# Will this change to a Trainium2 kernel pass its check?

The kernel runs 4 model parts in a row (eva02, gmlpl, whispd, pythia410) on the 8 cores of one Trainium2 chip. It is written with Tile and Bass and kept as a source tree under src/, which a build step joins into one file. The check builds it, runs it in the instruction-level simulator with the race detector on, and compares the outputs with a reference. The source before the change passes.

## The change

~~~diff
--- a/src/common/kit.py
+++ b/src/common/kit.py
@@ -13,10 +13,13 @@
     fill: object = None
     ropes: object = None
     mem: object = None
+    gates: dict = field(default_factory=dict)
     vecs: dict = field(default_factory=dict)
     @property
     def nc(self):
         return self.tc.nc
+    def gate(self, stage, ins):
+        self.gates.setdefault(stage, ins)
     def buf(self, name):
         return self.arena.get(name)
 
--- a/src/common/matmul.py
+++ b/src/common/matmul.py
@@ -1,8 +1,10 @@
 from src.common.dims import ACT, ALU
 def chain(kit, out, pairs, tile_position=None, start=True, stop=True):
-    pairs = list(pairs)
+    pairs, first = list(pairs), None
     for i, (lhsT, rhs) in enumerate(pairs):
-        kit.nc.tensor.matmul(out, lhsT, rhs, start=start and i == 0, stop=stop and i == len(pairs) - 1, tile_position=tile_position)
+        ins = kit.nc.tensor.matmul(out, lhsT, rhs, start=start and i == 0, stop=stop and i == len(pairs) - 1, tile_position=tile_position)
+        first = first or ins
+    return first
 def copy_out(kit, engine, out, ps):
     if engine == "act":
         kit.nc.scalar.copy(out, ps)
--- a/src/common/reduce.py
+++ b/src/common/reduce.py
@@ -4,6 +4,5 @@
 def add_up(kit, ps, every, turn, biases, ones):
     nc = kit.nc
     terms = [(turn, every[:, r, :]) for r in range(CORES)] + [(ones, b) for b in biases]
-    for i, (lhsT, rhs) in enumerate(terms):
-        nc.tensor.matmul(ps, lhsT, rhs, start=i == 0, stop=i == len(terms) - 1)
+    return [nc.tensor.matmul(ps, lhsT, rhs, start=i == 0, stop=i == len(terms) - 1) for i, (lhsT, rhs) in enumerate(terms)][0]
 
--- a/src/common/tokens.py
+++ b/src/common/tokens.py
@@ -6,15 +6,9 @@
     def one(i, at):
         lhsT, rhs, first, last = terms[i]
         base = LOW * (i % 2)
-        nc.tensor.matmul(ps[base : base + own, at], lhsT, rhs[:, at], start=first, stop=last, tile_position=(0, base), skip_group_check=True)
-    if halves_last:
-        for at in cols:
-            for i in range(len(terms)):
-                one(i, at)
-    else:
-        for i in range(len(terms)):
-            for at in cols:
-                one(i, at)
+        return nc.tensor.matmul(ps[base : base + own, at], lhsT, rhs[:, at], start=first, stop=last, tile_position=(0, base), skip_group_check=True)
+    order = [(i, at) for at in cols for i in range(len(terms))] if halves_last else [(i, at) for i in range(len(terms)) for at in cols]
+    return [one(i, at) for i, at in order][0]
 def added(kit, out, x, ps, own, tmp, cols):
     for at in cols:
         kit.nc.vector.tensor_tensor(out=tmp[:own, at], in0=x[:, at], in1=ps[:own, at], op=ALU.add)
--- a/src/eva02/down.py
+++ b/src/eva02/down.py
@@ -14,7 +14,8 @@
         raw, hg = kit.buf(f"eva02.hidall.{x}#{t}"), kit.buf(f"eva02.hg.{x}#{t}")
         nc.vector.tensor_tensor(out=hg[:], in0=raw[:, :, :own], in1=gains[:, :, t].unsqueeze(2).to_broadcast([HP, CORES, own]), op=ALU.mult)
         for r in range(CORES):
-            nc.tensor.matmul(gram[:], raw[:, r, :own], raw[:, r, :], start=t == 0 and r == 0, stop=t == HT - 1 and r == CORES - 1)
+            ins = nc.tensor.matmul(gram[:], raw[:, r, :own], raw[:, r, :], start=t == 0 and r == 0, stop=t == HT - 1 and r == CORES - 1)
+            kit.gate(f"e.down.{x}", ins)
         yield Work(0.5)
         if t == HT - 1:
             mv = statistics(kit, gram, own)
--- a/src/eva02/mix.py
+++ b/src/eva02/mix.py
@@ -9,7 +9,8 @@
     mixall, wo, x1, n2, h2T = kit.buf(f"eva02.mixall.{x}"), kit.buf("eva02.wo"), *(kit.buf(f"eva02.{n}.{x}") for n in ("xb", "n2", "h2T"))
     yield Wait(3.0)
     ps = kit.arena.bank(bank, [128, D], FP32, "wo")
-    tokens.products(kit, ps, own, HALVES, ((mixall[:, r, :], wo[:, r, :], r < 2, r >= CORES - 2) for r in range(CORES)), halves_last=True)
+    first = tokens.products(kit, ps, own, HALVES, ((mixall[:, r, :], wo[:, r, :], r < 2, r >= CORES - 2) for r in range(CORES)), halves_last=True)
+    kit.gate(f"e.mix.{x}", first)
     yield Work(2.2)
     tokens.added(kit, x1[:], x1[:], ps, own, x1, HALVES)
     mv = norm.row_stats(kit, x1[:], own, D, EPS)
--- a/src/eva02/mlp.py
+++ b/src/eva02/mlp.py
@@ -14,7 +14,8 @@
         for half in range(2):
             for i, ps in enumerate((gate, up)):
                 out = ps[:].rearrange("p (r j) -> p r j", j=own)
-                chain(kit, out, ((w[i][:, 4 * half + c, cols], h2[half][:, :, c, :]) for c in range(CH // 2)), start=half == 0, stop=half == 1)
+                first = chain(kit, out, ((w[i][:, 4 * half + c, cols], h2[half][:, :, c, :]) for c in range(CH // 2)), start=half == 0, stop=half == 1)
+                kit.gate(f"e.mlp.{x}", first)
                 yield Work(4 * n / 1950)
         sg = sgs.take()
         nc.scalar.activation(sg[:], gate[:], ACT.Silu, bias=kit.vecs["eva02.b_gate"][:, t : t + 1])
--- a/src/gmlpl/gate.py
+++ b/src/gmlpl/gate.py
@@ -26,7 +26,8 @@
         out = ps[m][:, t0 - part.t0 :] if i >= part.source and part.t0 else ps[m][:]
         cols = slice(t0 if i >= part.source and part.t0 else part.t0, part.t0 + n)
         lhsT = kit.buf(f"gmlpl.vn.{i}")[:rows, 128 * m : 128 * m + 128]
-        nc.tensor.matmul(out, lhsT, wT[:rows, i, cols], start=i == 0, stop=True, skip_group_check=True)
+        ins = nc.tensor.matmul(out, lhsT, wT[:rows, i, cols], start=i == 0, stop=True, skip_group_check=True)
+        kit.gate(f"g.gate.{x}", ins)
     def gate(m):
         at = slice(part.t0, part.t0 + n)
         nc.vector.scalar_tensor_tensor(out=side[:], in0=ps[m][:], scalar=kit.vecs["gmlpl.g_s"][:, m : m + 1], in1=term[:, m, at], op0=ALU.mult, op1=ALU.add)
--- a/src/gmlpl/inproj.py
+++ b/src/gmlpl/inproj.py
@@ -22,7 +22,8 @@
     yield Wait(4.0)
     for i, (s0, rows) in enumerate(sources):
         ps, at = banks.take([rows, CHANNELS], FP32, "v"), s0 - part.t0
-        chain(kit, ps[:], [(ROWS.ones(kit, rows), kit.vecs["gmlpl.b_v"])] + [(flat[:, c, at : at + rows], wv[:, c, :]) for c in range(CH)])
+        first = chain(kit, ps[:], [(ROWS.ones(kit, rows), kit.vecs["gmlpl.b_v"])] + [(flat[:, c, at : at + rows], wv[:, c, :]) for c in range(CH)])
+        kit.gate(f"g.in.{x}", first)
         nc.scalar.activation(vg[:rows, i, :], ps[:], ACT.Gelu_apprx_tanh)
         nc.vector.bn_stats(out=stats[:rows, i, :], in_=vg[:rows, i, :])
         yield Work(1.4)
--- a/src/gmlpl/out.py
+++ b/src/gmlpl/out.py
@@ -27,7 +27,8 @@
     total = kit.buf(f"gmlpl.sum.{o}")
     ps = kit.arena.bank(bank, [out.rows, SLICE], FP32, "gsum")
     ident, ones = kit.consts.ident[: out.rows, : out.rows], ROWS.ones(kit, out.rows)
-    reduce.add_up(kit, ps[:], kit.buf(f"gmlpl.partall.{o}"), ident, [kit.vecs["gmlpl.b_out"]], ones)
+    first = reduce.add_up(kit, ps[:], kit.buf(f"gmlpl.partall.{o}"), ident, [kit.vecs["gmlpl.b_out"]], ones)
+    kit.gate(f"g.out.{o}", first)
     copy_out(kit, "act", total[:], ps[:])
     yield Work(0.7)
 
--- a/src/schedule.py
+++ b/src/schedule.py
@@ -93,53 +93,55 @@
     kit.stream.pump("eva02.wup")
     vectors(kit)
     BLOCKS.turn(kit, 7)
-    kit.stream.pump("eva02.wdown#5")
     rest = {"r.attend": e_attend.run(kit, pr), "r.mix": e_mix.run(kit, pr, 4, 6, 2)}
     rest |= {"r.mlp": e_mlp.run(kit, pr, Banks(kit.arena, 4, 4), 6.0), "r.down": e_down.run(kit, pr, 4, 6, 4.0)}
     fill.add("rest", *(marked(*item) for item in rest.items()))
     fill.chain(e_attend.run(kit, pb))
     enter(kit, "e.mix")
     fill.chain(e_mix.run(kit, pb, 0, 2, 2))
+    kit.stream.pump("eva02.wdown#1", kit.gates["e.mix.b"])
     enter(kit, "e.mlp")
-    kit.stream.pump("gmlpl.wpos")
-    g_prep.lower(kit)
     fill.add("terms", e_terms.run(kit, 6, 7))
     fill.chain(e_mlp.run(kit, pb, Banks(kit.arena, 0, 4), 4.0))
+    kit.stream.pump("gmlpl.wpos", kit.gates["e.mlp.b"])
+    g_prep.lower(kit)
     fill.add("spatial", g_prep.turn(kit, Banks(kit.arena, 6, 2)), g_prep.terms(kit, Banks(kit.arena, 6, 2)))
     fill.finish("terms")
     enter(kit, "e.down")
-    fill.chain(e_down.run(kit, pb, 0, 2, 3.0))
+    fill.chain(e_down.run(kit, pb, 0, 2, 1.0))
+    w_prep.send_memory(kit)
     kit.wires.gather(y0[:, 0:64, :], kit.buf("eva02.y.b")[:], "R p f -> S R p f")
     fill.add("mask", w_prep.causal(kit, 6))
     fill.finish("spatial")
     fill.reach("r.attend")
     enter(kit, "g.in")
     g_plan.COLS.widen(kit)
-    kit.stream.pump("gmlpl.wu")
+    kit.stream.pump("gmlpl.wu", kit.gates["e.down.b"])
     fill.chain(g_inproj.gather(kit, Banks(kit.arena, 2, 2)))
     fill.chain(g_inproj.side_half(kit, gb, Banks(kit.arena, 0, 2), g_config.SOURCES[:2]))
     fill.chain(g_inproj.gate_half(kit, gb, Banks(kit.arena, 2, 2)))
     fill.reach("r.mix")
     enter(kit, "g.gate")
-    kit.stream.pump("whispd.wcv")
+    kit.stream.pump("whispd.wcv", kit.gates["g.in.b"])
     fill.chain(g_gate.run(kit, gb, 0, 0.5, True))
     fill.reach("r.mlp")
     enter(kit, "g.out")
     g_prep.picks(kit)
     w_plan.COLS.widen(kit)
-    kit.stream.pump("whispd.wcq")
+    kit.stream.pump("whispd.wcq", kit.gates["g.gate.b"])
     fill.chain(g_out.run(kit, g_config.ODD, 0, 3.5))
     kit.wires.gather(kit.buf("whispd.x")[:].rearrange("p (r f) -> p r f", f=g_config.SLICE), kit.buf("gmlpl.sum.odd")[:], "R p f -> S p R f")
     fill.finish("rest")
     enter(kit, "w.self")
     w_prep.compact(kit)
     fill.add("source", w_prep.source(kit, 6))
-    kit.stream.pump("whispd.wdown")
+    kit.stream.pump("whispd.wo2", kit.gates["g.out.odd"])
     kit.consts.turned_rows(kit)
     fill.finish("mask")
     kit.wires.gather(y0[:, 64:80, :], kit.buf("eva02.y.r")[:], "R p f -> S R p f")
     fill.chain(w_self.run(kit))
     fill.finish("source")
+    kit.stream.pump("whispd.wdown", kit.gates["w.heads.q"])
     fill.add("gmlp", g_inproj.side_half(kit, gc, Banks(kit.arena, 6, 2), g_config.SOURCES[2:]), g_inproj.gate_half(kit, gc, Banks(kit.arena, 6, 2)), g_gate.run(kit, gc, 6, 3.0, False), *(g_out.run(kit, o, 6, 4.0) for o in g_config.OTHERS))
     results.split_rows(kit, kit.outs[0], y0, [(row, 0, 8, j0, n) for part, base in ((pb, 0), (pr, 64)) for row, n, j in part.pieces for j0 in [base + j]])
     enter(kit, "w.cross")
--- a/src/whispd/common.py
+++ b/src/whispd/common.py
@@ -21,7 +21,8 @@
         for i in range(2):
             at = slot(kit, i)
             lhsT, rhs = (w[:, c, at], hT[:, c, :]) if c < CH else (bias[:, at], HEAD_ROWS.ones(kit, N))
-            nc.tensor.matmul(ps[HD * i : HD * i + HD, :], lhsT, rhs, start=c == 0, stop=c == CH, skip_group_check=True)
+            ins = nc.tensor.matmul(ps[HD * i : HD * i + HD, :], lhsT, rhs, start=c == 0, stop=c == CH, skip_group_check=True)
+            kit.gate("w.heads." + name, ins)
     copy_out(kit, engine, out[:], ps[:])
 def divided(kit, mixT, out, sums):
     inv = kit.buf("whispd.inv")
@@ -35,6 +36,7 @@
     for j in range(CORES // 2):
         for lhsT, rhs in ((every[:, 2 * j, :], w[:, j, :]), (every[:HD, 2 * j + 1, :], w2[:, j, :])):
             for at in COLS:
-                nc.tensor.matmul(ps[:, at], lhsT, rhs[:, at], start=False, stop=j == CORES // 2 - 1 and lhsT.shape[0] == HD)
+                ins = nc.tensor.matmul(ps[:, at], lhsT, rhs[:, at], start=False, stop=j == CORES // 2 - 1 and lhsT.shape[0] == HD)
+                kit.gate(f"w.proj.{bias.offset}", ins)
     nc.vector.tensor_tensor(out=out, in0=x, in1=ps[:, :D], op=ALU.add)
 
--- a/src/whispd/plan.py
+++ b/src/whispd/plan.py
@@ -21,7 +21,7 @@
     heads = [("w" + n, (P, CH, TRIO), BF16, "g.in" if n in ("ck", "cv") else "g.out", "w.self" if n in ("ck", "cv") else "w.self" if n in "qkv" else "w.cross") for n in ("q", "k", "v", "cq", "ck", "cv")]
     one = heads + [
         ("mem", (96, 2, D), BF16, "boot", "e.attend"),
-        ("memT", (P, CH, PART), BF16, "boot", "e.mix"),
+        ("memT", (P, CH, PART), BF16, "boot", "e.down"),
         ("wcv2", (P, CH, P), BF16, "w.self", "w.self"),
         ("bcv2", (1, P), BF16, "w.self", "w.self"),
         ("ckT", (P, MEM), BF16, "w.self", "w.cross"),
--- a/src/whispd/prep.py
+++ b/src/whispd/prep.py
@@ -14,7 +14,8 @@
             kit.nc.tensor.transpose(ps[:, c, :], mem[:, half, c::CH], kit.consts.ident[:96, :96])
         copy_out(kit, "act" if half else "dve", memT[:, :, 96 * half : 96 * half + 96], ps[:])
         yield Work(0.9)
-    kit.wires.gather(kit.mem[:, :, :, :], memT[:], "R p c m -> S R p c m")
+def send_memory(kit):
+    kit.wires.gather(kit.mem[:, :, :, :], kit.buf("whispd.memT")[:], "R p c m -> S R p c m")
 def compact(kit):
     for i in range(2):
         at, to = common.slot(kit, i), slice(HD * i, HD * i + HD)
~~~

## Review

The change moves several stream pumps in src/schedule.py, gives them a gate instruction, and lets whispd.memT live until e.down. What does src/schedule.py hold in its first 80 lines?

~~~text
$ cat -n src/schedule.py | sed -n '1,80p'
1	from contextlib import ExitStack
2	from src.common import arena, consts, exchange, results, warm
3	from src.common.arena import Banks, Ring
4	from src.common.dims import BF16, CORES
5	from src.common.interleave import Fillers, marked
6	from src.common.kit import Kit
7	from src.common.stream import Stream
8	from src.common.vectors import Rows
9	from src.eva02 import attend as e_attend
10	from src.eva02 import boot as e_boot
11	from src.eva02 import config as e_config
12	from src.eva02 import down as e_down
13	from src.eva02 import load as e_load
14	from src.eva02 import mix as e_mix
15	from src.eva02 import mlp as e_mlp
16	from src.eva02 import plan as e_plan
17	from src.eva02 import qkv as e_qkv
18	from src.eva02 import terms as e_terms
19	from src.gmlpl import config as g_config
20	from src.gmlpl import gate as g_gate
21	from src.gmlpl import inproj as g_inproj
22	from src.gmlpl import load as g_load
23	from src.gmlpl import out as g_out
24	from src.gmlpl import plan as g_plan
25	from src.gmlpl import prep as g_prep
26	from src.pythia410 import attend as p_attend
27	from src.pythia410 import load as p_load
28	from src.pythia410 import out as p_out
29	from src.pythia410 import plan as p_plan
30	from src.pythia410 import prep as p_prep
31	from src.pythia410 import qkv as p_qkv
32	from src.vectors import BLOCKS
33	from src.whispd import cross_attn as w_cross
34	from src.whispd import load as w_load
35	from src.whispd import mlp as w_mlp
36	from src.whispd import plan as w_plan
37	from src.whispd import prep as w_prep
38	from src.whispd import self_attn as w_self
39	STAGES = (
40	    "boot", "e.qkv", "e.attend", "e.mix", "e.mlp", "e.down", "g.in", "g.gate", "g.out",
41	    "w.self", "w.cross", "w.mlp", "p.attend", "p.out", "end",
42	)
43	def run(tc, ins, outs):
44	    landing = e_plan.landing() + g_plan.landing() + w_plan.landing() + p_plan.landing()
45	    bufs = consts.plan("boot", "end") + Rows.plan() + BLOCKS.plan() + landing + e_plan.bufs() + g_plan.bufs() + w_plan.bufs() + p_plan.bufs()
46	    with ExitStack() as stack:
47	        plan = stack.enter_context(arena.opened(tc, bufs, STAGES))
48	        small = stack.enter_context(tc.tile_pool(name="small", bufs=6))
49	        kit = Kit(tc, ins, outs, plan, small, pid=tc.nc.partition_id(), fill=Fillers())
50	        kit.stream = Stream(kit)
51	        kit.fill.idle = lambda us: warm.idle(kit, us)
52	        y0 = tc.nc.dram_tensor("y0_all", [CORES, 80, e_config.D], BF16)
53	        y1 = tc.nc.dram_tensor("y1_all", [416, CORES, g_config.SLICE], BF16)
54	        kit.mem = tc.nc.dram_tensor("mem_all", [CORES, 128, 6, 192], BF16)
55	        dsts = [kit.buf(b.name)[:] for b in landing] + [y0[:, :, :], y1[:, :, :], kit.mem[:, :, :, :]]
56	        kit.wires = stack.enter_context(exchange.opened(tc, dsts, 48))
57	        stack.enter_context(tc.manual_schedule())
58	        begin(kit)
59	        layers(kit, y0, y1)
60	def enter(kit, stage):
61	    kit.arena.now = stage
62	def begin(kit):
63	    kit.consts = consts.Consts(kit)
64	    kit.consts.warm(kit)
65	    warm.idle(kit, 5.0)
66	    e_load.first(kit)
67	    w_load.memory(kit)
68	    kit.nc.gpsimd.memset(kit.buf("vec.rows")[:], 0.0)
69	    kit.stream.now(kit.nc.sync, ["vec.rows"], BLOCKS.moves(kit))
70	    e_load.owned(kit)
71	    for load in (e_load.stream, g_load.stream, w_load.stream, p_load.stream):
72	        load(kit)
73	def vectors(kit):
74	    sp, load = kit.nc.sync, kit.stream.now
75	    load(sp, ["rows"], [*e_plan.ROWS.moves(kit), *g_plan.ROWS.moves(kit), *w_plan.HEAD_ROWS.moves(kit), *w_plan.ROWS.moves(kit), *p_plan.ROWS.moves(kit)])
76	    load(sp, ["gmlpl.cols"], g_plan.COLS.moves(kit))
77	    load(sp, ["whispd.cols"], w_plan.COLS.moves(kit))
78	    load(sp, ["pythia410.cols"], p_plan.COLS.moves(kit))
79	    load(sp, ["pythia410.angle"], p_load.angles(kit))
80	def layers(kit, y0, y1):
~~~

Stream from src.common.stream serves each pump, and the diff gives pump a second argument. Does pump in src/common/stream.py accept a gate, and how does it make loads wait?

~~~text
$ cat -n src/common/stream.py | sed -n '1,80p'
1	from concourse import mybir
2	TURNS = 20
3	class Stream:
4	    def __init__(self, kit):
5	        self.kit, self.loads, self.count = kit, [], 0
6	        self.sems = [kit.tc.alloc_semaphore(f"load{i}") for i in range(TURNS)]
7	    def now(self, engine, names, moves):
8	        kit, sem = self.kit, self.sems[self.count % TURNS]
9	        self.count += 1
10	        tiles, moves = [kit.buf(n) for n in names], list(moves)
11	        with kit.tc.tile_critical(name=f"load_{self.count}", done={(sem, 16 * len(moves)): tiles}):
12	            with kit.nc.allow_non_contiguous_dma(reason="a few values a partition"):
13	                for dst, src in moves:
14	                    engine.dma_start(out=dst, in_=src).then_inc(sem, 16)
15	    def add(self, name, moves):
16	        self.loads.append((name, moves))
17	    def pump(self, last, gate=None):
18	        assert any(name == last for name, _ in self.loads), last
19	        if gate is not None:
20	            nop, dep = self.kit.nc.sync.nop(), mybir.DependencyInfo(mybir.DependencyClass.Sync, mybir.DependencyReason.DATA)
21	            self.kit.tc.add_manual_dep(nop.ins, gate.ins.name, dep, reason="weights beside compute")
22	        while self.loads:
23	            name, moves = self.loads.pop(0)
24	            self.now(self.kit.nc.sync, [name], moves())
25	            if name == last:
26	                return
~~~

The gate in src/common/stream.py lines 17 to 26 puts a nop with a manual dependency on the sync engine, before loads that rotate over 20 semaphores. Hazards now open: a sync queue that blocks behind a gate, a reader emitted before its load, a reused load semaphore. Fillers run pieces between the chains, so a filler may be emitted before a pump that now comes later. How do chain, add, finish and reach in src/common/interleave.py order these pieces?

~~~text
$ cat -n src/common/interleave.py | sed -n '1,80p'
1	from dataclasses import dataclass, field
2	class Work(float):
3	    pass
4	class Wait(float):
5	    pass
6	class Mark(str):
7	    pass
8	def marked(name, steps):
9	    yield from steps
10	    yield Mark(name)
11	@dataclass
12	class Filler:
13	    name: str
14	    steps: object
15	    ready: float = 0.0
16	@dataclass
17	class Fillers:
18	    now: float = 0.0
19	    queue: list = field(default_factory=list)
20	    open: object = None
21	    marks: set = field(default_factory=set)
22	    idle: object = None
23	    def add(self, name, *stages):
24	        self.queue.append(Filler(name, (what for steps in stages for what in steps), self.now))
25	    def step(self):
26	        f = self.open
27	        try:
28	            what = next(f.steps)
29	        except StopIteration:
30	            self.queue.remove(f)
31	            self.open = None
32	            return
33	        if isinstance(what, Mark):
34	            self.marks.add(what)
35	        elif isinstance(what, Wait):
36	            f.ready, self.open = self.now + what, None
37	        else:
38	            self.now += what
39	    def reach(self, mark):
40	        while mark not in self.marks:
41	            if self.open is None:
42	                self.open = next((f for f in self.queue if f.ready <= self.now), None)
43	            if self.open is None:
44	                self.now = min(f.ready for f in self.queue)
45	                continue
46	            self.step()
47	    def spend(self, us):
48	        end = self.now + us
49	        while self.now < end:
50	            if self.open is None:
51	                self.open = next((f for f in self.queue if f.ready <= self.now), None)
52	            if self.open is None:
53	                until = min([end, *(f.ready for f in self.queue)])
54	                self.idle(until - self.now)
55	                self.now = until
56	                continue
57	            self.step()
58	    def finish(self, *names):
59	        while left := [f for f in self.queue if f.name in names]:
60	            if self.open is None:
61	                self.open = left[0]
62	            self.step()
63	    def chain(self, steps):
64	        for what in steps:
65	            if isinstance(what, Wait):
66	                self.spend(what)
67	            else:
68	                self.now += what
~~~

Those lines showed fillers stepping only when a chain yields Wait or when finish or reach is called. The pump in the mlp stage now follows the terms filler. The pump names the last load, so the order of registration decides what each pump issues. In which order does src/eva02/load.py register its weights?

~~~text
$ cat -n src/eva02/load.py | sed -n '1,60p'
1	from concourse import bass
2	from src.eva02.config import CH, D, HP, HT, KT, PARTS
3	from src.eva02.plan import COLS, FIRST
4	def first(kit):
5	    sp, act, ins, load = kit.nc.sync, kit.nc.scalar, kit.ins, kit.stream.now
6	    cs = kit.buf("eva02.cs")
7	    for i in range(KT):
8	        load(sp, [f"eva02.x#{i}"], [(kit.buf(f"eva02.x#{i}")[:], ins["eva02_x"][128 * i : 128 * i + 128, :])])
9	    kit.consts.load(kit, act)
10	    load(act, ["eva02.cs"], [(cs[:, :, 32 * i : 32 * i + 32], ins[f"eva02_{key}"].rearrange("(t p) f -> p t f", p=128)) for i, key in enumerate(("cos", "sin"))])
11	    for key in "kvq":
12	        load(act, ["eva02.w" + key], [(kit.buf("eva02.w" + key)[:], ins[f"eva02_w_{key}"].rearrange("(p c) n -> p c n", c=CH))])
13	    load(sp, ["eva02.first.cols"], FIRST.moves(kit))
14	    row = kit.buf("eva02.bqkv")
15	    load(sp, ["eva02.bqkv"], [(row[:, i, :], ins["eva02_b_" + n].rearrange("(o n) -> o n", o=1)) for i, n in enumerate("qkv")])
16	def owned(kit):
17	    sp, ins, load = kit.nc.sync, kit.ins, kit.stream.now
18	    for part in PARTS:
19	        xo = kit.buf(f"eva02.xo.{part.name}")
20	        load(sp, [f"eva02.xo.{part.name}"], [(xo[row : row + n, :], ins["eva02_x"][bass.ds(kit.pid * n + t0, n), :]) for t0, n, row in part.pieces])
21	    load(sp, ["eva02.bo"], [(kit.buf("eva02.bo")[:], ins["eva02_b_o"].rearrange("(o n) -> o n", o=1).to_broadcast([64, D]))])
22	    load(sp, ["eva02.cols"], COLS.moves(kit))
23	def stream(kit):
24	    def whole(name, src):
25	        kit.stream.add(name, lambda: [(kit.buf(name)[:], src)])
26	    ins = kit.ins
27	    whole("eva02.wo", ins["eva02_w_o"].rearrange("(k p) n -> p k n", p=128))
28	    for key in ("gate", "up"):
29	        whole("eva02.w" + key, ins[f"eva02_w_{key}"].rearrange("(p c) n -> p c n", c=CH))
30	    src = ins["eva02_w_down"].rearrange("(r t p) n -> p t r n", t=HT, p=HP)
31	    for k in range(2 * HT):
32	        whole(f"eva02.wdown#{k}", src[:, k // 2, 4 * (k % 2) : 4 * (k % 2) + 4, :])
~~~

The order is eva02.wo, wgate, wup, then wdown#0 up to 2*HT-1, so the new pump to wdown#1 leaves later blocks for the pump to gmlpl.wpos. The terms filler runs inside e_mlp.run of part b, before the pump to gmlpl.wpos has been emitted in the new order. Which tiles does src/eva02/terms.py read, and does it touch a wdown block?

~~~text
$ cat -n src/eva02/terms.py | sed -n '1,60p'
1	from concourse import bass
2	from src.common.dims import ALU, FP32, P
3	from src.common.interleave import Wait, Work
4	from src.eva02.config import D, HCH, HT
5	from src.vectors import BLOCKS
6	HALVES = (slice(0, 512), slice(512, D))
7	ROWS = 64
8	def run(kit, bank, spread_bank):
9	    nc = kit.nc
10	    w = [kit.buf(f"eva02.wdown#{i}") for i in range(6)]
11	    own, two, every = (kit.buf("eva02." + n) for n in ("own12", "two12", "all12"))
12	    at = BLOCKS.at["eva02.g_hid"][0]
13	    gb = kit.buf("vec.cols16")[:112, at : at + 2 * HCH]
14	    ps = kit.arena.bank(bank, [2, P], FP32, "s12")
15	    for k in range(HCH):
16	        r, t = k // HT, k % HT
17	        nc.tensor.matmul(ps[:], gb[:, k::HCH], w[2 * t + r // 4][:, r % 4, bass.ds(kit.pid * P, P)], start=k == 0, stop=k == HCH - 1)
18	    nc.vector.tensor_copy(two[:, 0, :], ps[:])
19	    nc.vector.tensor_tensor(out=own[:], in0=ps[:], in1=two[:, 0, :], op=ALU.subtract)
20	    nc.vector.tensor_copy(two[:, 1, :], own[:])
21	    kit.wires.gather(every[:], two[:], "R p i f -> S p i R f")
22	    yield Work(2.0)
23	    yield Wait(4.0)
24	    sums = [every[:, i].rearrange("p r f -> p (r f)") for i in range(2)]
25	    for i, out in enumerate((kit.buf("eva02.s1"), kit.buf("eva02.s2"))):
26	        pick = kit.consts.ident[0:2, i : i + 1].to_broadcast([2, ROWS])
27	        for at in HALVES:
28	            ps = kit.arena.bank(spread_bank, [ROWS, 512], FP32, "spread")
29	            nc.tensor.matmul(ps[:], pick, sums[0][:, at], start=True, stop=False)
30	            nc.tensor.matmul(ps[:], pick, sums[1][:, at], start=False, stop=i == 0)
31	            if i == 1:
32	                nc.tensor.matmul(ps[:], kit.consts.ones[0:1, :ROWS], kit.vecs["eva02.b_down"][0:1, at], start=False, stop=True)
33	            nc.scalar.copy(out[:, at], ps[:])
34	            yield Work(0.7)
~~~

In src/eva02/terms.py lines 10 and 17 the terms filler reads all blocks wdown#0 to wdown#5 in its first piece, before any yield; in the new order blocks from #2 on are issued only after e_mlp.run of part b. Where does src/eva02/mlp.py yield Wait, so that terms may be stepped before the pump?

~~~text
$ cat -n src/eva02/mlp.py | sed -n '1,50p'
1	from src.common.arena import Banks, Ring
2	from src.common.dims import ACT, ALU, FP32
3	from src.common.interleave import Wait, Work
4	from src.common.matmul import chain
5	from src.eva02.config import CH, HP, HT
6	def run(kit, part, banks, wait):
7	    nc, x, own, n = kit.nc, part.name, part.own, part.n
8	    h2, w = [kit.buf(f"eva02.h2all{i}.{x}") for i in range(2)], [kit.buf("eva02.w" + a) for a in ("gate", "up")]
9	    sgs = Ring(kit.arena, f"eva02.sg.{x}", 2)
10	    yield Wait(wait)
11	    for t in range(HT):
12	        hid, cols = kit.buf(f"eva02.hid.{x}#{t}"), slice(HP * t, HP * t + HP)
13	        gate, up = (banks.take([HP, n], FP32, name) for name in ("gate", "up"))
14	        for half in range(2):
15	            for i, ps in enumerate((gate, up)):
16	                out = ps[:].rearrange("p (r j) -> p r j", j=own)
17	                chain(kit, out, ((w[i][:, 4 * half + c, cols], h2[half][:, :, c, :]) for c in range(CH // 2)), start=half == 0, stop=half == 1)
18	                yield Work(4 * n / 1950)
19	        sg = sgs.take()
20	        nc.scalar.activation(sg[:], gate[:], ACT.Silu, bias=kit.vecs["eva02.b_gate"][:, t : t + 1])
21	        nc.vector.scalar_tensor_tensor(out=hid[:], in0=up[:], scalar=kit.vecs["eva02.b_up"][:, t : t + 1], in1=sg[:], op0=ALU.add, op1=ALU.mult)
22	        kit.wires.scatter(kit.buf(f"eva02.hidall.{x}#{t}")[:, :, :own], hid[:], "R p (S j) -> S p R j", j=own)
~~~

The place of the rest filler in its own waits decides whether terms gets its turn, since the queue in src/common/interleave.py takes the first ready entry. What Work and Wait does src/eva02/attend.py yield?

~~~text
$ cat -n src/eva02/attend.py | sed -n '1,80p'
1	from src.common.arena import Banks, Ring
2	from src.common.dims import ACT, ALU, AX, BF16, FP32
3	from src.common.interleave import Work
4	from src.common.matmul import copy_out
5	from src.eva02.config import HD, KT, N
6	def run(kit, part):
7	    x = part.name
8	    scores, turned, outs = (Banks(kit.arena, *b) for b in part.banks)
9	    rings = {n: Ring(kit.arena, f"eva02.{n}.{x}", 3) for n in ("p", "pT")}
10	    units = [(t0, rows, h) for t0, rows in part.tiles for h in range(2)]
11	    ps, mx, soft, raw, flat, out = ({} for _ in range(6))
12	    last = len(units) - 1
13	    for u in range(-2, last + 3):
14	        if u + 2 <= last:
15	            ps[u + 2] = score(kit, scores, *units[u + 2])
16	        if 0 <= u + 1 <= last:
17	            mx[u + 1] = maximum(kit, ps[u + 1], units[u + 1][1])
18	        if 0 <= u <= last:
19	            soft[u] = weights(kit, rings["p"], ps.pop(u), mx.pop(u), units[u][1])
20	            raw[u] = turn(kit, turned, soft.pop(u), units[u][1])
21	        if 0 <= u - 1 <= last:
22	            flat[u - 1] = rings["pT"].take()
23	            copy_out(kit, "act" if part.shared and u % 2 else "dve", flat[u - 1][:, :, : units[u - 1][1]], raw.pop(u - 1)[:])
24	        if 0 <= u - 2 <= last:
25	            t0, rows, h = units[u - 2]
26	            out[t0] = out.get(t0) or outs.take([128, rows], FP32, "mix")
27	            weighted(kit, out[t0], flat.pop(u - 2), rows, h)
28	            if h == 1:
29	                at = part.place(t0)
30	                copy_out(kit, "act", kit.buf(f"eva02.mixT.{x}")[:, at : at + rows], out.pop(t0)[:])
31	        yield Work(1.6)
32	    at = 0
33	    for _, own, row in part.pieces:
34	        mixT = kit.buf(f"eva02.mixT.{x}")[:, at : at + 8 * own]
35	        kit.wires.scatter(kit.buf(f"eva02.mixall.{x}")[:, :, row : row + own], mixT, "R p (S j) -> S p R j", j=own)
36	        at += 8 * own
37	def score(kit, banks, t0, rows, h):
38	    head, kT = slice(HD * h, HD * h + HD), kit.buf("eva02.kT")
39	    ps = banks.take([rows, 1024], FP32, "score")
40	    for a, b in ((0, 512), (512, N)):
41	        kit.nc.tensor.matmul(ps[:, a:b], kit.buf("eva02.qT")[head, t0 : t0 + rows], kT[head, a:b], start=True, stop=True)
42	    return ps
43	def maximum(kit, ps, rows):
44	    mx = kit.small.tile([128, 1], FP32, name="row_max")
45	    kit.nc.vector.tensor_reduce(out=mx[:rows], in_=ps[:, :N], axis=AX.X, op=ALU.max, negate=True)
46	    return mx
47	def weights(kit, ring, ps, mx, rows):
48	    nc, p, sums = kit.nc, ring.take(), kit.small.tile([128, 2], FP32, name="row_sum")
49	    nc.scalar.activation(p[:rows], ps[:, :N], ACT.Exp, bias=mx[:rows], accum_out=sums[:rows, 0:1])
50	    nc.vector.reciprocal(sums[:rows, 1:2], sums[:rows, 0:1])
51	    nc.vector.tensor_scalar(out=p[:rows], in0=p[:rows], scalar1=sums[:rows, 1:2], scalar2=None, op0=ALU.mult)
52	    return p
53	def turn(kit, banks, p, rows):
54	    ps = banks.take([128, KT, rows], BF16, "pT")
55	    for kt in range(KT):
56	        kit.nc.tensor.transpose(ps[:, kt, :], p[:rows, 128 * kt : 128 * kt + 128], kit.consts.ident[:rows, :rows])
57	    return ps
58	def weighted(kit, out, pT, rows, h):
59	    at, v = slice(HD * h, HD * h + HD), kit.buf("eva02.v")
60	    for kt in range(KT):
61	        kit.nc.tensor.matmul(out[at, :], v[:, kt, at], pT[:, kt, :rows], start=kt == 0, stop=kt == KT - 1)
~~~

The piece e_mix for part r precedes r.mlp in the rest filler, and part b passes through it before mlp. What Work and Wait does src/eva02/mix.py yield?

~~~text
$ cat -n src/eva02/mix.py | sed -n '1,50p'
1	from src.common import norm, tokens
2	from src.common.arena import Banks
3	from src.common.dims import CORES, FP32
4	from src.common.interleave import Wait, Work
5	from src.eva02.config import CH, D, EPS
6	HALVES = (slice(0, 512), slice(512, D))
7	def run(kit, part, bank, turn_bank, turns):
8	    x, own = part.name, part.own
9	    mixall, wo, x1, n2, h2T = kit.buf(f"eva02.mixall.{x}"), kit.buf("eva02.wo"), *(kit.buf(f"eva02.{n}.{x}") for n in ("xb", "n2", "h2T"))
10	    yield Wait(3.0)
11	    ps = kit.arena.bank(bank, [128, D], FP32, "wo")
12	    tokens.products(kit, ps, own, HALVES, ((mixall[:, r, :], wo[:, r, :], r < 2, r >= CORES - 2) for r in range(CORES)), halves_last=True)
13	    yield Work(2.2)
14	    tokens.added(kit, x1[:], x1[:], ps, own, x1, HALVES)
15	    mv = norm.row_stats(kit, x1[:], own, D, EPS)
16	    norm.apply(kit, n2[:], x1[:], mv, own)
17	    yield Wait(3.0)
18	    norm.feature_major(kit, Banks(kit.arena, turn_bank, turns), n2[:], own, CH, lambda c: h2T[:, c, :], kit.vecs["eva02.g_m"], kit.vecs["eva02.b_m"])
19	    for i in range(2):
20	        kit.wires.gather(kit.buf(f"eva02.h2all{i}.{x}")[:], h2T[:, 4 * i : 4 * i + 4, :], "R p c j -> S p R c j")
21	    yield Work(0.6)
~~~

HT and the tiles of the parts set the number of pieces in mlp and attend. What do the eva02 config lines show for HT and the parts?

~~~text
$ grep -rnE 'HT\b|HCH|PART|wdown|hidall|own|KT|CH =' src/eva02/config.py
5:CH = 8
6:HT, HP = 3, 112
7:HCH = HID // HP
8:KT = N // 128
13:    own: int
20:        return 8 * self.own
28:PART_B = Part(
36:PART_R = Part("r", 16, ((0, 16, 0),), ((0, 128),), False, ((4, 1, 2), (6, 1, 1), (7, 1, 1)))
37:PARTS = (PART_B, PART_R)
~~~

With the Wait and Work values printed, rest ends its six r.attend pieces inside the Wait of e_mlp (9.2 to 13.2 after part b's attention), yields the r.mix Wait at 12.4, and terms (ready at 9.2) starts before the pump. How do Tile and the simulator treat reads of a never written tile in lib/concourse?

~~~text
$ grep -rnE '(uninit|unwritten|never written|before (it )?(is |was )?writ|not been written|without a writ|no writer|undefined read)' lib/concourse
(library or docs, not printed)
~~~

The grep pointed to lib/concourse/bass_interp_rust.pyi lines 453 to 465: a default-on check raises on reads of unwritten or foreign bytes. The build must get that far, and the hazard of missing gate keys stays open. Which lines of src/gmlpl give x, o and run, so that the keys g.in.b, g.gate.b and g.out.odd exist?

~~~text
$ grep -rnE 'x = |x, |, o = |def (run|gather|side_half|gate_half)|out\.name|name\b.*"(odd|b)"|PART_B|ODD' src/gmlpl
src/gmlpl/config.py:21:PART_B = Part("b", 24, 0, 0, 2, 0)
src/gmlpl/config.py:23:PARTS = (PART_B, PART_C)
src/gmlpl/config.py:31:ODD = Out("odd", PART_B, 1, 96, 2)
src/gmlpl/config.py:32:OTHERS = (Out("even", PART_B, 0, 96, 2), Out("c0", PART_C, 0, 128, 1), Out("c1", PART_C, 128, 128, 1), Out("c2", PART_C, 256, 64, 1))
src/gmlpl/inproj.py:7:def gather(kit, turn_banks):
src/gmlpl/inproj.py:18:def side_half(kit, part, banks, sources):
src/gmlpl/inproj.py:19:    nc, x = kit.nc, part.name
src/gmlpl/inproj.py:30:def gate_half(kit, part, banks):
src/gmlpl/inproj.py:31:    nc, x, n = kit.nc, part.name, part.n
src/gmlpl/gate.py:5:def run(kit, part, bank, wait, together):
src/gmlpl/gate.py:6:    nc, x, n = kit.nc, part.name, part.n
src/gmlpl/plan.py:5:from src.gmlpl.config import CH, CHANNELS, D, HID, M, N, ODD, OTHERS, OWN, PARTS, SHIFT, SLICE, SOURCES
src/gmlpl/plan.py:38:        x, own, n, last = part.name, part.own, part.n, LAST[part.name]
src/gmlpl/plan.py:48:    for o in (ODD, *OTHERS):
src/gmlpl/plan.py:54:        x, own, last = part.name, part.own, LAST[part.name]
src/gmlpl/plan.py:59:    return out + [Buf(f"gmlpl.partall.{o.name}", (o.rows, CORES, SLICE), BF16, "boot", LAST["c"]) for o in (ODD, *OTHERS)]
src/gmlpl/out.py:13:def run(kit, out, bank, wait):
src/gmlpl/out.py:14:    nc, o, part = kit.nc, out.name, out.part
src/gmlpl/out.py:16:    x = kit.buf("eva02.y.b")[:, :D]
~~~

Names b and odd fit the keys. What exactly does the simulator raise on when an instruction reads unwritten bytes or bytes of another tensor?

~~~text
$ cat -n lib/concourse/bass_interp_rust.pyi | sed -n '445,485p'
(library or docs, not printed)
~~~

By bass_interp_rust.pyi lines 461 to 463 a read of unwritten or foreign bytes raises by default, while check_uninitialized_reads is on. The early terms read of wdown#2 to #5 is worked out. Does the run on the changed kernel stop there?

## Verdict

1. The change cuts the pump to eva02.wdown#5 before attention to wdown#1 after e_mix; wdown#2 to #5 now come with gmlpl.wpos, after e_mlp.run of part b.
2. Before, schedule.py line 96 issued all six blocks before line 106 added terms. terms.py lines 10 and 17 read all six in its first piece, before any yield.
3. Now the turn of terms decides. Counted from the end of part b's attention: rest (six r.attend pieces of 1.6) runs two in e_mix's first Wait (3.2), then Work 2.2 (5.4), two in the second Wait (8.6), Work 0.6 (9.2). e_mlp's Wait(4.0) ends at 13.2. Two more pieces reach 12.4; then r.mix yields Wait(3.0), ready at 15.4. terms, ready at 9.2, is opened at 12.4, before the pump.
4. With check_uninitialized_reads at its default, the simulator raises on a read of unwritten or foreign bytes (bass_interp_rust.pyi lines 461 to 463). This weighs most: bad read.
5. Gates: the gmlpl keys b and odd exist. Load order and the 20-semaphore rotation are unchanged. A blocked sync queue was not traced fully: open, less likely.
6. memT to e.down: its fit was not summed; open. A build refusal of the early read is also open.

Forecast: bad read.

## The check

~~~text
tile_stack_eva02_gmlpl_whispd_pythia410.py: 51 modules, 1962 lines
E   concourse.bass_interp.WorkerFailure: Worker process crashed during simulation: 1 (exit code 1), 2 (exit code 1), 3 (exit code 1), 4 (exit code 1), 5 (exit code 1), 6 (exit code 1), 7 (exit code 1), 8 (exit code 1)
E   Worker 1 raised RuntimeError: Attempt to read data for sbuf tensor eva02_wdown#2_183_1042 (id: 164) accessed memory that's potentially conflicting with
E     - eva02_x#4_43_191 (debug: Some(OpDebugInfo(OpDebugInfoData { op_name: None, tensorizer_id: None, filename: Some("tile_stack_eva02_gmlpl_whispd_pythia410.py"), lineno: Some(93), bass_funcname: Some("common_arena__Arena.fresh"), kernel_name: Some("test_tile_stack_eva02_gmlpl_whispd_pythia410:timed_kernel"), 
E    [len(self.mem_ids) = 320]
E   caused by RuntimeError: in instruction I-1050: OpDebugInfo(OpDebugInfoData { op_name: None, tensorizer_id: None, filename: Some("tile_stack_eva02_gmlpl_whispd_pythia410.py"), lineno: Some(1161), bass_funcname: Some("eva02_terms__run"), kernel_name: Some("test_tile_stack_eva02_gmlpl_whispd_pythia410:timed_kernel"), 
E   (The other workers' errors are in this exception's `raised`, and on stderr.)
1 failed
~~~

## Finding the cause

The run confirmed the bad read: tensor eva02_wdown#2 read in eva02_terms__run over bytes of eva02_x#4. What does src/schedule.py now hold from line 90 to 150, and which filler pieces follow each pump?

~~~text
$ cat -n src/schedule.py | sed -n '90,150p'
90	    fill.add("turn", w_prep.turn_memory(kit, 6))
91	    fill.finish("q", "turn")
92	    enter(kit, "e.attend")
93	    kit.stream.pump("eva02.wup")
94	    vectors(kit)
95	    BLOCKS.turn(kit, 7)
96	    rest = {"r.attend": e_attend.run(kit, pr), "r.mix": e_mix.run(kit, pr, 4, 6, 2)}
97	    rest |= {"r.mlp": e_mlp.run(kit, pr, Banks(kit.arena, 4, 4), 6.0), "r.down": e_down.run(kit, pr, 4, 6, 4.0)}
98	    fill.add("rest", *(marked(*item) for item in rest.items()))
99	    fill.chain(e_attend.run(kit, pb))
100	    enter(kit, "e.mix")
101	    fill.chain(e_mix.run(kit, pb, 0, 2, 2))
102	    kit.stream.pump("eva02.wdown#1", kit.gates["e.mix.b"])
103	    enter(kit, "e.mlp")
104	    fill.add("terms", e_terms.run(kit, 6, 7))
105	    fill.chain(e_mlp.run(kit, pb, Banks(kit.arena, 0, 4), 4.0))
106	    kit.stream.pump("gmlpl.wpos", kit.gates["e.mlp.b"])
107	    g_prep.lower(kit)
108	    fill.add("spatial", g_prep.turn(kit, Banks(kit.arena, 6, 2)), g_prep.terms(kit, Banks(kit.arena, 6, 2)))
109	    fill.finish("terms")
110	    enter(kit, "e.down")
111	    fill.chain(e_down.run(kit, pb, 0, 2, 1.0))
112	    w_prep.send_memory(kit)
113	    kit.wires.gather(y0[:, 0:64, :], kit.buf("eva02.y.b")[:], "R p f -> S R p f")
114	    fill.add("mask", w_prep.causal(kit, 6))
115	    fill.finish("spatial")
116	    fill.reach("r.attend")
117	    enter(kit, "g.in")
118	    g_plan.COLS.widen(kit)
119	    kit.stream.pump("gmlpl.wu", kit.gates["e.down.b"])
120	    fill.chain(g_inproj.gather(kit, Banks(kit.arena, 2, 2)))
121	    fill.chain(g_inproj.side_half(kit, gb, Banks(kit.arena, 0, 2), g_config.SOURCES[:2]))
122	    fill.chain(g_inproj.gate_half(kit, gb, Banks(kit.arena, 2, 2)))
123	    fill.reach("r.mix")
124	    enter(kit, "g.gate")
125	    kit.stream.pump("whispd.wcv", kit.gates["g.in.b"])
126	    fill.chain(g_gate.run(kit, gb, 0, 0.5, True))
127	    fill.reach("r.mlp")
128	    enter(kit, "g.out")
129	    g_prep.picks(kit)
130	    w_plan.COLS.widen(kit)
131	    kit.stream.pump("whispd.wcq", kit.gates["g.gate.b"])
132	    fill.chain(g_out.run(kit, g_config.ODD, 0, 3.5))
133	    kit.wires.gather(kit.buf("whispd.x")[:].rearrange("p (r f) -> p r f", f=g_config.SLICE), kit.buf("gmlpl.sum.odd")[:], "R p f -> S p R f")
134	    fill.finish("rest")
135	    enter(kit, "w.self")
136	    w_prep.compact(kit)
137	    fill.add("source", w_prep.source(kit, 6))
138	    kit.stream.pump("whispd.wo2", kit.gates["g.out.odd"])
139	    kit.consts.turned_rows(kit)
140	    fill.finish("mask")
141	    kit.wires.gather(y0[:, 64:80, :], kit.buf("eva02.y.r")[:], "R p f -> S R p f")
142	    fill.chain(w_self.run(kit))
143	    fill.finish("source")
144	    kit.stream.pump("whispd.wdown", kit.gates["w.heads.q"])
145	    fill.add("gmlp", g_inproj.side_half(kit, gc, Banks(kit.arena, 6, 2), g_config.SOURCES[2:]), g_inproj.gate_half(kit, gc, Banks(kit.arena, 6, 2)), g_gate.run(kit, gc, 6, 3.0, False), *(g_out.run(kit, o, 6, 4.0) for o in g_config.OTHERS))
146	    results.split_rows(kit, kit.outs[0], y0, [(row, 0, 8, j0, n) for part, base in ((pb, 0), (pr, 64)) for row, n, j in part.pieces for j0 in [base + j]])
147	    enter(kit, "w.cross")
148	    fill.chain(w_cross.run(kit))
149	    enter(kit, "w.mlp")
150	    fill.chain(w_mlp.run(kit))
~~~

Line 102 pumps to wdown#1, line 104 adds terms and line 106 pumps the rest, so the cause stands as printed. The pump to whispd.wdown also moved, behind w_self.run and the source filler. Which tiles does src/whispd/prep.py read in compact and source?

~~~text
$ grep -rnE 'kit\.buf\(|^def |kit\.mem|yield' src/whispd/prep.py
8:def turn_memory(kit, first_bank):
9:    mem, memT = kit.buf("whispd.mem"), kit.buf("whispd.memT")
16:        yield Work(0.9)
17:def send_memory(kit):
18:    kit.wires.gather(kit.mem[:, :, :, :], kit.buf("whispd.memT")[:], "R p c m -> S R p c m")
19:def compact(kit):
22:        kit.nc.gpsimd.tensor_copy(kit.buf("whispd.wcv2")[:, :, to], kit.buf("whispd.wcv")[:, :, at])
23:        kit.nc.gpsimd.tensor_copy(kit.buf("whispd.bcv2")[:, to], kit.vecs["whispd.b_cv"][:, at])
24:def source(kit, first_bank):
28:        kit.nc.sync.dma_start(out=part[:], in_=kit.mem[2 * g : 2 * g + 2].rearrange("r p c m -> p r c m"))
29:        yield Wait(3.0)
31:        yield Work(1.5)
33:        yield Work(2.0)
34:def keys(kit, banks, g, part):
35:    nc, w, bias = kit.nc, kit.buf("whispd.wck"), kit.vecs["whispd.b_ck"]
45:    copy_out(kit, "act" if g % 2 else "dve", kit.buf("whispd.ckT")[:, 2 * PART * g : 2 * PART * (g + 1)], ps[:])
46:def values(kit, banks, g, part):
47:    w, cv, bias = (kit.buf("whispd." + n) for n in ("wcv2", "cv", "bcv2"))
53:def causal(kit, bank):
54:    nc, mask = kit.nc, kit.buf("whispd.mask")
59:    nc.vector.tensor_copy(kit.buf("whispd.maskT")[:], ps[:])
60:    yield Work(0.3)
~~~

The error text shown above spells out the error of worker 1 alone. Which tensors and instructions do the other error lines of check.log name?

~~~text
$ grep -rnE 'Attempt to read|conflicting|in instruction I-|wdown' check.log
17:RuntimeError: in instruction I-1050: OpDebugInfo(OpDebugInfoData { op_name: None, tensorizer_id: None, filename: Some("tile_stack_eva02_gmlpl_whispd_pythia410.py"), lineno: Some(1161), bass_funcname: Some("eva02_terms__run"), kernel_name: Some("test_tile_stack_eva02_gmlpl_whispd_py
33:RuntimeError: Attempt to read data for sbuf tensor eva02_wdown#2_183_1042 (id: 164) accessed memory that's potentially conflicting with
37:RuntimeError: in instruction I-1050: OpDebugInfo(OpDebugInfoData { op_name: None, tensorizer_id: None, filename: Some("tile_stack_eva02_gmlpl_whispd_pythia410.py"), lineno: Some(1161), bass_funcname: Some("eva02_terms__run"), kernel_name: Some("test_tile_stack_eva02_gmlpl_whispd_py
53:RuntimeError: Attempt to read data for sbuf tensor eva02_wdown#2_183_1042 (id: 164) accessed memory that's potentially conflicting with
57:RuntimeError: in instruction I-1050: OpDebugInfo(OpDebugInfoData { op_name: None, tensorizer_id: None, filename: Some("tile_stack_eva02_gmlpl_whispd_pythia410.py"), lineno: Some(1161), bass_funcname: Some("eva02_terms__run"), kernel_name: Some("test_tile_stack_eva02_gmlpl_whispd_py
73:RuntimeError: Attempt to read data for sbuf tensor eva02_wdown#2_183_1042 (id: 164) accessed memory that's potentially conflicting with
77:RuntimeError: in instruction I-1050: OpDebugInfo(OpDebugInfoData { op_name: None, tensorizer_id: None, filename: Some("tile_stack_eva02_gmlpl_whispd_pythia410.py"), lineno: Some(1161), bass_funcname: Some("eva02_terms__run"), kernel_name: Some("test_tile_stack_eva02_gmlpl_whispd_py
93:RuntimeError: Attempt to read data for sbuf tensor eva02_wdown#2_183_1042 (id: 164) accessed memory that's potentially conflicting with
97:RuntimeError: in instruction I-1050: OpDebugInfo(OpDebugInfoData { op_name: None, tensorizer_id: None, filename: Some("tile_stack_eva02_gmlpl_whispd_pythia410.py"), lineno: Some(1161), bass_funcname: Some("eva02_terms__run"), kernel_name: Some("test_tile_stack_eva02_gmlpl_whispd_py
113:RuntimeError: Attempt to read data for sbuf tensor eva02_wdown#2_183_1042 (id: 164) accessed memory that's potentially conflicting with
117:RuntimeError: in instruction I-1050: OpDebugInfo(OpDebugInfoData { op_name: None, tensorizer_id: None, filename: Some("tile_stack_eva02_gmlpl_whispd_pythia410.py"), lineno: Some(1161), bass_funcname: Some("eva02_terms__run"), kernel_name: Some("test_tile_stack_eva02_gmlpl_whispd_p
133:RuntimeError: Attempt to read data for sbuf tensor eva02_wdown#2_183_1042 (id: 164) accessed memory that's potentially conflicting with
[cut]
~~~

The prep lines name wcv in compact, wck in keys, and wcv2, cv and bcv2 in values, so none of the listed tiles belongs to the late pump to wdown. Each printed read error in check.log names wdown#2 in eva02_terms__run. Does loading all six blocks behind the e.mix.b gate, ahead of terms, cure the read?

The message names a read of eva02_wdown#2 in eva02_terms__run that finds bytes of eva02_x#4. src/eva02/terms.py lines 10 and 17 read all six wdown blocks in the first piece of the terms filler. The change shortened the pump at src/schedule.py line 102 to eva02.wdown#1, so blocks #2 to #5 are emitted only with the pump to gmlpl.wpos at line 106. terms is added at line 104, and the Wait(4.0) of e_mlp.run in line 105 steps it first: rest uses up its r.attend pieces and then waits, so terms gets its turn. Its read of wdown#2 therefore precedes that block's load. The old pump to eva02.wdown#5 had stood ahead of terms.

~~~diff
--- a/src/schedule.py
+++ b/src/schedule.py
@@ -99,7 +99,7 @@
     fill.chain(e_attend.run(kit, pb))
     enter(kit, "e.mix")
     fill.chain(e_mix.run(kit, pb, 0, 2, 2))
-    kit.stream.pump("eva02.wdown#1", kit.gates["e.mix.b"])
+    kit.stream.pump("eva02.wdown#5", kit.gates["e.mix.b"])
     enter(kit, "e.mlp")
     fill.add("terms", e_terms.run(kit, 6, 7))
     fill.chain(e_mlp.run(kit, pb, Banks(kit.arena, 0, 4), 4.0))
~~~

The check likely passes: the six wdown loads stand before terms in program order, still gated by the first matmul of e.mix.b, and the later gates stay. The read error on wdown#2 should be gone; a blocked sync queue remains a smaller, untraced risk.

~~~text
tile_stack_eva02_gmlpl_whispd_pythia410.py: 51 modules, 1962 lines
Relative error of output 0 in the simulator: 4.868e-03
Relative error of output 1 in the simulator: 6.221e-03
Relative error of output 2 in the simulator: 7.748e-03
Relative error of output 3 in the simulator: 8.255e-03
1 passed
~~~

## Why

The changed src/schedule.py pumped only wdown#0 and #1 of the six wdown blocks before adding the terms filler; #2 to #5 came with the pump to gmlpl.wpos, after e_mlp.run of part b. The first piece of terms, in src/eva02/terms.py, multiplies with all six, and the wait of 4.0 in e_mlp.run let it be stepped before that pump. The run stopped in eva02_terms__run: a read of eva02_wdown#2 potentially conflicted with eva02_x#4. Extending one pump from wdown#1 to wdown#5 made the check pass; this also moved #2 to #5 from gate e.mlp.b to e.mix.b, so the runs do not separate place from gate. The kernel failed where wdown#2 to #5 were pumped behind e_mlp.run, and held where all six blocks were pumped before terms was added.

Read before the verdict: src/schedule.py:1-80, src/common/stream.py:1-80, src/common/interleave.py:1-80, src/eva02/load.py:1-60, src/eva02/terms.py:1-60, src/eva02/mlp.py:1-50, src/eva02/attend.py:1-80, src/eva02/mix.py:1-50, lib/concourse/bass_interp_rust.pyi:445-485.
